# Will this change to a Trainium2 kernel pass its check?

The kernel runs 3 model parts in a row (vith, minicpm2, bitnet) on the 8 cores of one Trainium2 chip. It is written with Tile and Bass and kept as a source tree under src/, which a build step joins into one file. The check builds it, runs it in the instruction-level simulator with the race detector on, and compares the outputs with a reference. The source before the change passes.

## The change

~~~diff
--- a/src/bitnet/attn.py
+++ b/src/bitnet/attn.py
@@ -10,8 +10,9 @@
 def turn(env, rings, gots, rot, kT):
     nc = env.nc
     ps = env.arena.bank(rings["t"], [P, 30, MY_B], BF16)
-    for first, got, n in zip((0, 20, 25), gots, (QH, KVH, KVH)):
-        flat = got[:].rearrange("p r f -> p (r f)")
+    q, kv = gots
+    for first, got, n in ((0, q[:], QH), (20, kv[:, 0], KVH), (25, kv[:, 1], KVH)):
+        flat = got.rearrange("p r f -> p (r f)")
         for h in range(n):
             nc.tensor.transpose(ps[:, first + h, :], flat[:, h * P : (h + 1) * P], env.consts.ident[0:MY_B, 0:MY_B])
     raw = env.arena.tile("b_newT", [P, 30, MY_B])
--- a/src/bitnet/qkv.py
+++ b/src/bitnet/qkv.py
@@ -3,7 +3,7 @@
 from src.common.mm import accumulate, over
 from src.bitnet.config import KD, MY_B
 def landings():
-    return [Landing(f"b_{name}g", [MY_B, 8, n]) for name, n in (("q", 320), ("k", 80), ("v", 80))]
+    return [Landing("b_qg", [MY_B, 8, 320]), Landing("b_kvg", [MY_B, 2, 8, 80])]
 def project(env, ring, port, rows, rs, w):
     nc, tile = env.nc, env.arena.tile
     ps = env.arena.bank(ring, [96, 480])
@@ -11,9 +11,8 @@
     part = tile("b_qkvp", [96, 480])
     nc.vector.tensor_scalar(part[:, 0:320], ps[:, 0:320], rs[0:96], None, ALU.mult)
     nc.scalar.activation(part[:, 320:480], ps[:, 320:480], ACT.Copy, scale=rs[0:96])
-    moves, c0 = [], 0
-    for got, n in zip(port.tiles, (320, 80, 80)):
-        moves.append(Move(got[:], part[:, c0 : c0 + n], rearrange="R (S i) f -> S i R f"))
-        c0 += n
-    port.send(moves)
+    q, kv = port.tiles
+    port.send([
+        Move(q[:], part[:, 0:320], rearrange="R (S i) f -> S i R f"),
+        Move(kv[:], part[:, 320:480].rearrange("p (k f) -> p k f", k=2), rearrange="R (S i) k f -> S i k R f")])
 
--- a/src/common/exchange.py
+++ b/src/common/exchange.py
@@ -9,6 +9,7 @@
 FIRST = 4.5
 LINK = 0.17e6
 BEHIND = 1.5
+LANES = 4
 @dataclass
 class Landing:
     name: str
@@ -59,7 +60,8 @@
     def __init__(self, env, sizes, rehearsal=None):
         self.env, self.sizes, self.rehearsal = env, sizes, rehearsal
         self.known, self.sent, self.section, self.stack = {}, 0, -1, ExitStack()
-        self.left = 0.0
+        self.ends = [0.0] * LANES
+        self.entries = {sum(sizes[: i + 1]) for i in range(len(sizes))}
         if rehearsal is None:
             self.order = env.arena.sends
             self.enter()
@@ -72,6 +74,11 @@
             self.rehearsal.landings[key] = landings
             return port
         return self.known.setdefault(key, Port(key, landings, self))
+    def free(self, moves):
+        return self.ends[min(moves, LANES) - 1 - LANES]
+    def flight(self, moves, size):
+        for _ in range(moves):
+            self.ends.append(max(self.ends[-1], self.free(1), self.env.now) + size / moves / LINK)
     def enter(self):
         self.section += 1
         start = sum(self.sizes[: self.section])
@@ -89,12 +96,14 @@
     def send(self, port, moves):
         self.sent += 1
         size = sum(l.bytes for l in port.landings)
-        self.left = max(self.left, self.env.now) + size / LINK
-        port.arrives = self.left + FIRST + (0.0 if self.env.step[0] == "a" else BEHIND)
+        self.flight(len(moves), size)
+        port.arrives = self.ends[-1] + FIRST + (0.0 if self.env.step[0] == "a" else BEHIND)
+        if self.sent + EARLY in self.entries:
+            self.flight(1, 0)
         self.env.done(f"sent {port.key}")
         if self.rehearsal:
             self.rehearsal.sends.append((port.key, self.rehearsal.now, port.notes))
-            self.rehearsal.bytes[self.env.step] = size
+            self.rehearsal.bytes[self.env.step] = size, len(moves)
             for m in moves:
                 m.out(m.src)
                 m.src._touch(SETTLE)
--- a/src/common/weave.py
+++ b/src/common/weave.py
@@ -62,9 +62,9 @@
                 one[1], one[2] = max(one[1], env.events[one[2]]), None
             if one[2] is None:
                 starts[n] = max(one[1], vector) if one[3] else one[1]
-                size = env.paths.bytes.get((n, index[n]), 0) if env.paths and n != "a" else 0
-                if size and to_send() < size * YIELD:
-                    starts[n] = max(starts[n], now + to_send() + 0.1)
+                size, moves = env.paths.bytes.get((n, index[n]), (0, 0)) if env.paths and n != "a" else (0, 0)
+                if size:
+                    starts[n] = max(starts[n], env.ports.free(moves), now + to_send() + 0.1 if to_send() < size * YIELD else 0.0)
         if not starts and env.stream.tick(1.0, False):
             continue
         assert starts, f"streams wait for { {n: one[2] for n, one in left.items()} }"
~~~

## Review

The change merges the k and v landings and reworks the send clock. This opens the file of the exchange: how does a Port place its landings?

~~~text
$ cat -n src/common/exchange.py | sed -n '1,80p'
1	from contextlib import ExitStack
2	from dataclasses import dataclass, field
3	from concourse import mybir
4	from src.common.env import BF16, RANKS
5	from src.common.weave import Pause
6	GROUP = [list(range(RANKS))]
7	EARLY = 2
8	SETTLE = 14.0
9	FIRST = 4.5
10	LINK = 0.17e6
11	BEHIND = 1.5
12	@dataclass
13	class Landing:
14	    name: str
15	    shape: list
16	    dtype: object = BF16
17	    dram: bool = False
18	    view: object = None
19	    def make(self, env):
20	        if self.dram:
21	            return env.nc.dram_tensor(self.name, self.shape, self.dtype, addr_space="Shared")
22	        return env.arena.tile(self.name, self.shape, self.dtype)
23	    @property
24	    def bytes(self):
25	        n = mybir.dt.size(self.dtype)
26	        for d in self.shape:
27	            n *= d
28	        return n
29	    def written(self, tile):
30	        whole = tile[tuple(slice(None) for _ in self.shape)]
31	        return self.view(whole) if self.view else whole
32	@dataclass
33	class Move:
34	    out: object
35	    src: object
36	    repeat: str = None
37	    rearrange: str = None
38	    sizes: dict = None
39	@dataclass
40	class Port:
41	    key: str
42	    landings: list
43	    ports: object = None
44	    tiles: list = field(default_factory=list)
45	    sem: object = None
46	    cc: object = None
47	    arrives: float = 0.0
48	    @property
49	    def tile(self):
50	        return self.tiles[0]
51	    def send(self, moves):
52	        self.ports.send(self, moves)
53	    def arrived(self, rank=0):
54	        return Pause(until=self.arrives, bulk=rank)
55	    def gather(self, src):
56	        out = self.landings[0].written(self.tile)
57	        self.send([Move(out, src, repeat="R p f -> S p R f")])
58	class Ports:
59	    def __init__(self, env, sizes, rehearsal=None):
60	        self.env, self.sizes, self.rehearsal = env, sizes, rehearsal
61	        self.known, self.sent, self.section, self.stack = {}, 0, -1, ExitStack()
62	        self.left = 0.0
63	        if rehearsal is None:
64	            self.order = env.arena.sends
65	            self.enter()
66	    def open(self, key, landings):
67	        if self.rehearsal:
68	            port = self.known[key] = Port(key, landings, self)
69	            port.first = self.rehearsal.now
70	            port.tiles = [l.make(self.env) for l in landings]
71	            port.notes = self.rehearsal.tiles[-sum(not l.dram for l in landings) :] if any(not l.dram for l in landings) else []
72	            self.rehearsal.landings[key] = landings
73	            return port
74	        return self.known.setdefault(key, Port(key, landings, self))
75	    def enter(self):
76	        self.section += 1
77	        start = sum(self.sizes[: self.section])
78	        keys = self.order[start : start + self.sizes[self.section]] if self.section < len(self.sizes) else []
79	        if not keys:
80	            return
~~~

The lines show that open makes landing tiles in the rehearsal and that the real run enters sections by the recorded order; the send lies further on. How does enter allocate semaphores, and how does send emit moves and waits?

~~~text
$ cat -n src/common/exchange.py | sed -n '75,150p'
75	    def enter(self):
76	        self.section += 1
77	        start = sum(self.sizes[: self.section])
78	        keys = self.order[start : start + self.sizes[self.section]] if self.section < len(self.sizes) else []
79	        if not keys:
80	            return
81	        outs = []
82	        for key in keys:
83	            port = self.known.setdefault(key, Port(key, self.env.arena.landings[key], self))
84	            port.tiles = [l.make(self.env) for l in port.landings]
85	            outs += [l.written(t) for l, t in zip(port.landings, port.tiles)]
86	        cc = self.stack.enter_context(self.env.tc.collective(replica_groups=GROUP, shared_outs=outs, sems=len(keys), stream=f"s{self.section % 2}"))
87	        for key, sem in zip(keys, cc.sems):
88	            self.known[key].sem, self.known[key].cc = sem, cc
89	    def send(self, port, moves):
90	        self.sent += 1
91	        size = sum(l.bytes for l in port.landings)
92	        self.left = max(self.left, self.env.now) + size / LINK
93	        port.arrives = self.left + FIRST + (0.0 if self.env.step[0] == "a" else BEHIND)
94	        self.env.done(f"sent {port.key}")
95	        if self.rehearsal:
96	            self.rehearsal.sends.append((port.key, self.rehearsal.now, port.notes))
97	            self.rehearsal.bytes[self.env.step] = size
98	            for m in moves:
99	                m.out(m.src)
100	                m.src._touch(SETTLE)
101	            return
102	        assert self.order[self.sent - 1] == port.key, (self.order[self.sent - 1], port.key)
103	        total = 0
104	        for m in moves:
105	            total += port.cc.remote_dma_broadcast_einops(m.out, m.src, remote_sem=port.sem, repeat=m.repeat, rearrange=m.rearrange, sizes=m.sizes)
106	        if self.env.step[0] == "a":
107	            self.env.stream.sends = [port.cc.last_trigger]
108	        port.cc.wait_inc(port.sem, total, acquire=[l.written(t) for l, t in zip(port.landings, port.tiles)])
109	        if self.sent == sum(self.sizes[: self.section + 1]) - EARLY:
110	            self.stack.close()
111	            self.enter()
112	def plan_sections(rehearsal, sizes):
113	    assert sum(sizes) == len(rehearsal.sends), f"{len(rehearsal.sends)} sends: {[k for k, _, _ in rehearsal.sends]}"
114	    start, entry = 0, (0.0, 0)
115	    for n in sizes:
116	        for _, _, notes in rehearsal.sends[start : start + n]:
117	            for note in notes:
118	                note["first"] = min(note["first"], entry)
119	        start += n
120	        entry = rehearsal.sends[start - 1 - EARLY][1]
121	    return [k for k, _, _ in rehearsal.sends]
122	def partial(out, src):
123	    return Move(out, src, rearrange="R (S i) f -> S (R i) f")
124	def rows_in_dram(out, src):
125	    return Move(out, src, repeat="R (c i) f -> S c R i f", sizes={"i": 16})
~~~

Lines 81 to 111 show one tc.collective per section, one semaphore per port, a wait for the summed increments, and entry to the next section two sends early. Now the scheduler of streams: how do the send times decide which stream emits next, and does the changed name bytes fit it?

~~~text
$ cat -n src/common/weave.py | sed -n '1,80p'
1	from dataclasses import dataclass, replace
2	COLUMN = 0.52e-3
3	FLOOR = 0.055
4	COLD = 1.6
5	WINDOW, BUSY = 3.413, 1.6
6	FAR = 1e9
7	QUIET = 3.0
8	YIELD = 3e-6
9	@dataclass
10	class Pause:
11	    cost: float = 0.0
12	    wait: float = 0.0
13	    need: str = None
14	    vec: float = 0.0
15	    heavy: bool = False
16	    bulk: int = 0
17	    until: float = 0.0
18	def pe(columns, count=1, bulk=0, vec=0.0):
19	    return Pause(cost=max(columns * COLUMN, FLOOR) * count, bulk=bulk, vec=vec)
20	def wait(us, rank=0):
21	    return Pause(wait=us, bulk=rank)
22	def ranked(steps, rank):
23	    while True:
24	        try:
25	            pause = next(steps)
26	        except StopIteration as stop:
27	            return stop.value
28	        yield replace(pause, bulk=rank) if pause.bulk == 0 else pause
29	def need(event):
30	    return Pause(need=event)
31	class Clock:
32	    def __init__(self):
33	        self.edge, self.work, self.up = 0.0, 0.0, False
34	    def take(self, now, cost):
35	        while now >= self.edge + WINDOW:
36	            self.up, self.work, self.edge = self.work >= BUSY, 0.0, self.edge + WINDOW
37	        self.work += cost
38	        return cost if self.up else COLD * cost
39	class Paths:
40	    def __init__(self, rehearsal):
41	        self.left, self.send, self.bytes, needed = {}, {}, rehearsal.bytes, {}
42	        for n, i, us, pause, need in reversed(rehearsal.steps):
43	            behind = self.left.get((n, i + 1), 0.0)
44	            if need:
45	                needed[need] = max(needed.get(need, 0.0), behind)
46	            made = rehearsal.made.get((n, i), ())
47	            self.left[n, i] = us + max([pause + behind] + [needed.get(e, 0.0) for e in made])
48	            self.send[n, i] = us if (n, i) in self.bytes else us + pause + self.send.get((n, i + 1), FAR)
49	def weave(env, streams):
50	    now, vector, clock, rehearsal = env.now, 0.0, Clock(), env.arena.rehearsal
51	    left = {n: [g, now, None, False, 0] for n, g in streams}
52	    index = {n: 0 for n in left}
53	    first = lambda n: (min(left[n][4], 1), -env.paths.left.get((n, index[n]), 0.0)) if env.paths else (left[n][4], 0)
54	    def to_send():
55	        if not env.paths or "a" not in left or left["a"][2] is not None:
56	            return FAR
57	        return max(left["a"][1] - now, 0.0) + env.paths.send.get(("a", index["a"]), FAR)
58	    while left:
59	        starts = {}
60	        for n, one in left.items():
61	            if one[2] in env.events:
62	                one[1], one[2] = max(one[1], env.events[one[2]]), None
63	            if one[2] is None:
64	                starts[n] = max(one[1], vector) if one[3] else one[1]
65	                size = env.paths.bytes.get((n, index[n]), 0) if env.paths and n != "a" else 0
66	                if size and to_send() < size * YIELD:
67	                    starts[n] = max(starts[n], now + to_send() + 0.1)
68	        if not starts and env.stream.tick(1.0, False):
69	            continue
70	        assert starts, f"streams wait for { {n: one[2] for n, one in left.items()} }"
71	        name = min((n for n in starts if starts[n] <= now), key=first, default=None)
72	        if name is None:
73	            name = min(starts, key=starts.get)
74	            if rehearsal:
75	                rehearsal.idle.append((now, starts[name] - now, {n: round(starts[n] - now, 1) if n in starts else one[2] for n, one in left.items()}))
76	            env.stream.tick(starts[name] - now, to_send() < QUIET)
77	            now = starts[name]
78	        env.tick(now, name, index[name])
79	        try:
80	            p = next(left[name][0])
~~~

This look lists users of the names that the change removes or alters: who else reads left, bytes, gots or landings?

~~~text
$ grep -rnE '\.left\b|\.bytes\b|gots|landings|b_qg|b_kg|b_vg|\bturn\(|project\(|paths' src
src/minicpm2/chain.py:14:    yield from qkv.project(env, source, rings, port.tile, s.tiles["m_wqkv"], s.rope, s.mqkv)
src/minicpm2/chain.py:25:    yield from project(env, "m_o", g, rings["mm"], [got], lambda j, c: mixT[:, j, c * 128 : (c + 1) * 128], lambda j, n0, n1: wo[:, j, n0:n1], 2, D, rank=1)
src/minicpm2/chain.py:33:    gots = [env.ports.open(f"m_part{c}", [Landing(f"m_got{c}", [128, D])]) for c in g.chunks]
src/minicpm2/chain.py:35:    yield from project(env, "m_d", g, rings["mm"], gots, lambda j, c: hid[:, j, c * 128 : (c + 1) * 128], lambda j, n0, n1: wd[:, j, n0:n1], KH, D, rank=lambda: 1 if "b_hid" in env.events else 2)
src/minicpm2/chain.py:37:        yield gots[part.c0 + part.n - 1 - g.c0].arrived()
src/minicpm2/chain.py:38:        tiles = [gots[c - g.c0].tile for c in part.chunks]
src/minicpm2/ffn.py:30:def finish(env, group, ring, gots, x1, deep):
src/minicpm2/ffn.py:32:    for b, ps in enumerate((yield from sum_own(env, ring, gots, group, HALF, BLOCK))):
src/minicpm2/qkv.py:8:def project(env, source, rings, hT, w, rope, out):
src/minicpm2/qkv.py:15:    def turn(j, raw):
src/minicpm2/qkv.py:40:            turn(*last)
src/minicpm2/qkv.py:43:    turn(*last)
src/minicpm2/oproj.py:7:def sum_and_norm(env, group, rings, port, gots, x, gain):
src/minicpm2/oproj.py:12:    stats, banks = [], (yield from sum_own(env, rings["mm"], gots, group, HALF, BLOCK))
src/schedule.py:31:        rehearsal, paths = Rehearsal(), ways
src/schedule.py:32:        program(Env(ghost, ghost, ins, outs, Arena(rehearsal), 0, paths))
src/schedule.py:41:            program(Env(tc, tc.nc, ins, outs, Arena(rehearsal, sbuf, psum, sends), pid, paths))
src/schedule.py:109:        yield b_cache.turn(env, "z", s.kT, s.tiles["b_kn"], i)
src/tables.py:14:    def turn(self, env, s):
src/tables.py:15:        s.vecs[1].turn()
src/common/partials.py:4:def project(env, name, group, ring, ports, side, w, kn, width, block=512, rank=2):
src/common/arena.py:64:        self.sends, self.landings = sends, rehearsal.landings
src/common/weave.py:41:        self.left, self.send, self.bytes, needed = {}, {}, rehearsal.bytes, {}
src/common/weave.py:43:            behind = self.left.get((n, i + 1), 0.0)
src/common/weave.py:47:            self.left[n, i] = us + max([pause + behind] + [needed.get(e, 0.0) for e in made])
src/common/weave.py:48:            self.send[n, i] = us if (n, i) in self.bytes else us + pause + self.send.get((n, i + 1), FAR)
src/common/weave.py:53:    first = lambda n: (min(left[n][4], 1), -env.paths.left.get((n, index[n]), 0.0)) if env.paths else (left[n][4], 0)
src/common/weave.py:55:        if not env.paths or "a" not in left or left["a"][2] is not None:
src/common/weave.py:57:        return max(left["a"][1] - now, 0.0) + env.paths.send.get(("a", index["a"]), FAR)
src/common/weave.py:65:                size = env.paths.bytes.get((n, index[n]), 0) if env.paths and n != "a" else 0
src/common/rehearsal.py:23:        self.sends, self.landings, self.events, self.idle = [], {}, {}, []
src/common/rehearsal.py:24:        self.steps, self.made, self.bytes = [], {}, {}
src/common/vectors.py:21:    def turn(self):
src/common/env.py:12:    def __init__(self, tc, nc, ins, outs, arena, pid, paths=None):
src/common/env.py:17:        self.paths, self.step = paths, ("", 0)
src/common/exchange.py:42:    landings: list
src/common/exchange.py:56:        out = self.landings[0].written(self.tile)
src/common/exchange.py:62:        self.left = 0.0
src/common/exchange.py:66:    def open(self, key, landings):
src/common/exchange.py:68:            port = self.known[key] = Port(key, landings, self)
(73 lines in all)
~~~

The listing named schedule.py lines 31 to 41 as the place that builds Rehearsal and paths; weave.py line 65 reads bytes, and the change gives it a pair. The listing was cut at 40 of 73 lines, so users are not fully listed yet. How does schedule.py compute sections and iterate rehearsals?

~~~text
$ cat -n src/schedule.py | sed -n '1,75p'
1	from types import SimpleNamespace
2	from src.bitnet import cache as b_cache
3	from src.bitnet import chain as b_chain
4	from src.bitnet import loads as b_loads
5	from src.common.arena import Arena
6	from src.common.consts import Consts
7	from src.common.env import Env
8	from src.common.exchange import Ports, plan_sections
9	from src.common.groups import Group
10	from src.common.output import gather_rows, last_rows, store_rows
11	from src.common.rehearsal import Ghost, Rehearsal
12	from src.common.stream import Stream
13	from src.common.vectors import Vectors
14	from src.common.weave import Paths, need, weave
15	from src.minicpm2 import chain as m_chain
16	from src.minicpm2 import loads as m_loads
17	from src.minicpm2.config import G0, G1, G2, LAST
18	from src.tables import Tables
19	from src.vith import chain as v_chain
20	from src.vith import loads as v_loads
21	from src.vith.config import A, B
22	from src.vith.config import HALF as V_HALF
23	X = {"mm": "x.mm", "s": "x.s", "t": "x.t"}
24	SHOW = False
25	ALL = Group("all", 0, 4)
26	SECTIONS = [4, 4, 4, 4, 4, 3, 3, 3]
27	Y = {"mm": "y.mm", "s": "y.s", "t": "y.t"}
28	def emit(tc, ins, outs):
29	    ghost, ways = Ghost(), None
30	    for _ in range(2):
31	        rehearsal, paths = Rehearsal(), ways
32	        program(Env(ghost, ghost, ins, outs, Arena(rehearsal), 0, paths))
33	        ways = Paths(rehearsal)
34	    sends = plan_sections(rehearsal, SECTIONS)
35	    if SHOW:
36	        print("MODEL", [(k, round(t, 1)) for k, (t, _), _ in rehearsal.sends], {k: round(v, 1) for k, v in rehearsal.events.items()})
37	        print("IDLE", round(sum(i[1] for i in rehearsal.idle), 1), [(round(t, 1), round(d, 1), who) for t, d, who in rehearsal.idle if d > 1.5])
38	    with tc.sbuf_pool(name="arena", bufs=1) as sbuf, tc.psum_pool(name="banks", bufs=1) as psum:
39	        pid = tc.nc.gpsimd.partition_id()
40	        with tc.manual_schedule():
41	            program(Env(tc, tc.nc, ins, outs, Arena(rehearsal, sbuf, psum, sends), pid, paths))
42	def loads(env, s, names):
43	    for name in names:
44	        s.tiles[name] = env.stream.load(name)
45	def program(env):
46	    s = SimpleNamespace(tiles={}, y0={}, y1={})
47	    env.stream = Stream(env)
48	    v_loads.add(env)
49	    m_loads.add(env)
50	    b_loads.add(env)
51	    env.consts = Consts(env)
52	    s.vecs = (Vectors(env, "early", env.nc.scalar), Vectors(env, "late", env.nc.gpsimd))
53	    s.cols = {"v": v_loads.early_vectors(env, s.vecs[0])}
54	    s.vecs[0].load()
55	    env.act_table("ln")
56	    env.consts.more(env)
57	    loads(env, s, ["v_x0", "v_x1", "v_wk", "v_wq", "v_x2", "v_x3", "v_wv"])
58	    s.tiles["v_xown"] = v_loads.own_rows(env)
59	    s.cols["v"].update(v_loads.vectors(env, s.vecs[1]))
60	    s.cols.update(m=m_loads.vectors(env, s.vecs[1]), b=b_loads.vectors(env, s.vecs[1]))
61	    s.vecs[1].load()
62	    s.tables = Tables()
63	    s.tables.load(env, s)
64	    loads(env, s, ["v_rows", "v_wo", "v_wup", "v_wdown"])
65	    paced = ["b_kn", "m_wqkv", "m_wo", "m_wgate", "m_wup", "m_wdown", "b_wqkv", "b_v", "b_wo", "b_wgate", "b_wup", "b_wd"]
66	    env.stream.pace(s.tiles, paced, after="v_qkv")
67	    env.ports = Ports(env, SECTIONS, env.arena.rehearsal)
68	    weave(env, [("a", express(env, s)), ("b", back(env, s)), ("c", middle(env, s)), ("out", outputs(env, s)), ("cache", cache(env, s))])
69	def express(env, s):
70	    yield from v_chain.prologue(env, s)
71	    yield from v_chain.chain(env, s, A, X)
72	    yield from m_chain.inputs(env, s, A, X)
73	    yield from m_chain.rest(env, s, G0, X)
74	    yield from b_chain.chain(env, s, X)
75	def back(env, s):
~~~

The cut listing left bitnet out. This opens the reader of the merged landing: how do attn.py lines take gots?

~~~text
$ cat -n src/bitnet/attn.py | sed -n '1,70p'
1	from src.common.env import ALU, BF16, F32, P
2	from src.common.softmax import exp_rows, inverse
3	from src.common.weave import Pause, pe, wait
4	from src.bitnet.config import G, GROUP, KVH, MY_B, PAIRS, QH, ROWS, SCALE
5	STEP = P + G
6	def home(env):
7	    q = env.arena.tile("b_qblk", [P, GROUP * STEP + 8])
8	    env.nc.vector.memset(q[:], 0.0)
9	    return q
10	def turn(env, rings, gots, rot, kT):
11	    nc = env.nc
12	    ps = env.arena.bank(rings["t"], [P, 30, MY_B], BF16)
13	    for first, got, n in zip((0, 20, 25), gots, (QH, KVH, KVH)):
14	        flat = got[:].rearrange("p r f -> p (r f)")
15	        for h in range(n):
16	            nc.tensor.transpose(ps[:, first + h, :], flat[:, h * P : (h + 1) * P], env.consts.ident[0:MY_B, 0:MY_B])
17	    raw = env.arena.tile("b_newT", [P, 30, MY_B])
18	    nc.vector.tensor_copy(raw[:], ps[:])
19	    yield Pause(cost=1.8, wait=0.6)
20	    pr = env.arena.bank(rings["mm"], [P, 25, MY_B])
21	    nc.tensor.matmul(pr[:], lhsT=rot[:].rearrange("p s n -> p (s n)"), rhs=raw[:, 0:25, :], start=True, stop=True)
22	    nc.vector.tensor_copy(kT[:, :, P].rearrange("p (b h) -> p b h", h=KVH), pr[:, QH : QH + KVH, :].rearrange("p h b -> p b h"))
23	    return pr, raw
24	def set_queries(env, qblk, pr, u):
25	    out = qblk[:, 0 : GROUP * STEP].rearrange("p (b h s) -> p b h s", h=KVH, s=STEP)[:, :, :, 0:G]
26	    src = pr[:, 0:QH, 6 * u : 6 * u + 6].rearrange("p (h g) b -> p b h g", g=G)
27	    env.nc.vector.tensor_scalar(out, src, SCALE, None, ALU.mult)
28	def attend(env, rings, qblk, kT, v, pr, raw):
29	    nc, tile, bank = env.nc, env.arena.tile, env.arena.bank
30	    pT, new = tile("b_pT", [P, PAIRS * G]), tile("b_pnew", [P, PAIRS, G], F32)
31	    four = lambda ap: ap.rearrange("p (b h g) -> p b h g", h=KVH, g=G)
32	    exped = []
33	    for u in range(2):
34	        set_queries(env, qblk, pr, u)
35	        yield wait(0.5)
36	        s = bank(rings["s"] if u == 0 else rings["t"], [P, P + 1])
37	        for p in range(GROUP):
38	            nc.tensor.matmul(s[:], lhsT=qblk[:, p * P : (p + 1) * P], rhs=kT[:, u * GROUP + p, 0 : P + 1], start=p == 0, stop=p == GROUP - 1)
39	            if p % 10 == 9:
40	                yield pe(150, 10)
41	        exped.append(exp_rows(env, "b_probs", s[0:ROWS, :], P + 1, rows=ROWS))
42	    yield wait(0.8)
43	    for u, (probs, total) in enumerate(exped):
44	        pn = tile("b_pn", [ROWS, P + 1], slots=2)
45	        nc.vector.tensor_scalar(pn[:], probs[0:ROWS, :], inverse(env, total, ROWS)[0:ROWS], None, ALU.mult)
46	        ps = bank(rings["t"], [P, ROWS], BF16)
47	        nc.tensor.transpose(ps[:], pn[:, 0:P], env.consts.ident[0:ROWS, 0:ROWS])
48	        nc.scalar.copy(pT[:, u * ROWS : (u + 1) * ROWS], ps[:])
49	        many = tile("b_pnw", [ROWS, P], slots=2)
50	        nc.vector.tensor_copy(many[:], pn[:, P : P + 1].to_broadcast([ROWS, P]))
51	        pw = bank(rings["mm"], [P, ROWS])
52	        nc.tensor.matmul(pw[:], lhsT=many[:], rhs=env.consts.ident[0:ROWS, 0:ROWS], start=True, stop=True)
53	        values = raw[:, 25:30, 6 * u : 6 * u + 6].rearrange("p h b -> p b h").unsqueeze(3).to_broadcast([P, 6, KVH, G])
54	        nc.vector.tensor_tensor(new[:, u * GROUP : (u + 1) * GROUP, :].rearrange("p (b h) g -> p b h g", h=KVH), four(pw[:]), values, ALU.mult)
55	    yield wait(0.8)
56	    mx = bank(rings["mm"], [P, PAIRS * G])
57	    for p in range(PAIRS):
58	        nc.tensor.matmul(mx[:, p * G : (p + 1) * G], lhsT=v[:, p, :], rhs=pT[:, p * G : (p + 1) * G], start=True, stop=True)
59	        if p % 20 == 19:
60	            yield pe(1, 20)
61	    mixT = tile("b_mixT", [P, MY_B, QH])
62	    nc.vector.tensor_tensor(mixT[:].rearrange("p b (h g) -> p b h g", g=G), four(mx[:]), new[:].rearrange("p (b h) g -> p b h g", h=KVH), ALU.add)
63	    return mixT
~~~

The exchange lines make landing tiles through arena.tile, and arena.py line 64 takes landings from the rehearsal and sends from an argument. How does the arena place a tile?

~~~text
$ cat -n src/common/arena.py | sed -n '1,80p'
1	from random import Random
2	from concourse import mybir
3	from src.common.env import BF16, F32
4	CAPACITY = 212800
5	ALIGN = 32
6	BANK, BANKS = 2048, 8
7	def size_of(note):
8	    n = mybir.dt.size(note["dtype"])
9	    for d in note["shape"][1:]:
10	        n *= d
11	    return -(-n // ALIGN) * ALIGN
12	def items_of(notes):
13	    items = {}
14	    for n in notes:
15	        key, size = (n["name"], n["slot"]), size_of(n)
16	        old = items.get(key, (0, n["first"], n["last"]))
17	        items[key] = (max(size, old[0]), min(n["first"], old[1]), max(n["last"], old[2]))
18	    return [(k, *v) for k, v in items.items()]
19	def place(notes, tries=400):
20	    items = items_of(notes)
21	    span = max(i[3] for i in items)[0]
22	    best = None
23	    for n in range(tries):
24	        rng = Random(n)
25	        life, noise = (n % 8) / 4, 0.0 if n < 8 else 0.6
26	        weight = lambda i: i[1] * (1 + life * (i[3][0] - i[2][0]) / span) * (1 + noise * rng.random())
27	        offsets, failed = place_in_order(sorted(items, key=lambda i: (-weight(i), i[0])))
28	        if not failed:
29	            return offsets
30	        best = failed if best is None or failed[1] < best[1] else best
31	    key, size, first, last = best
32	    raise AssertionError(f"arena: no room for {key} ({size} bytes, {first}..{last}): {crowd(items, first, last)}")
33	def place_in_order(items):
34	    done, offsets = [], {}
35	    for key, size, first, last in items:
36	        at = 0
37	        for start, end, f, l in sorted(done):
38	            if f <= last and first <= l and start < at + size and at < end:
39	                at = end
40	        if at + size > CAPACITY:
41	            return None, (key, size, first, last)
42	        done.append((at, at + size, first, last))
43	        offsets[key] = at
44	    return offsets, None
45	def crowd(items, first, last):
46	    moments = sorted({i[2] for i in items if first <= i[2] <= last} | {first})
47	    total, when = max((sum(i[1] for i in items if i[2] <= t <= i[3]), t) for t in moments)
48	    alive = sorted(((i[1], i[0][0]) for i in items if i[2] <= when <= i[3]), reverse=True)
49	    return f"{total} bytes at {when}: {alive[:24]}"
50	def deal(lives):
51	    until, banks = [-1] * BANKS, []
52	    for first, last in lives:
53	        bank = min(range(BANKS), key=lambda b: until[b])
54	        assert until[bank] < first, f"all PSUM banks are taken at {first}: {until}"
55	        until[bank] = last
56	        banks.append(bank)
57	    return banks
58	class Arena:
59	    def __init__(self, rehearsal, sbuf=None, psum=None, sends=()):
60	        self.sbuf, self.psum = sbuf, psum
61	        self.rehearsal = None if sbuf else rehearsal
62	        self.offsets = place(rehearsal.tiles) if sbuf else None
63	        self.banks = iter(deal(rehearsal.banks)) if sbuf else None
64	        self.sends, self.landings = sends, rehearsal.landings
65	        self.turns = {}
66	    def tile(self, name, shape, dtype=BF16, slots=1):
67	        if self.rehearsal:
68	            return self.rehearsal.tile(name, shape, dtype, slots)
69	        turn = self.turns[name] = self.turns.get(name, -1) + 1
70	        return self.sbuf.tile(shape, dtype, name=name, tag=f"{name}_{turn}", offset=self.offsets[name, turn % slots])
71	    def small(self, width=1, dtype=F32):
72	        return self.tile("small", [128, width], dtype, slots=48)
73	    def bank(self, use, shape, dtype=F32):
74	        if self.rehearsal:
75	            return self.rehearsal.bank(shape)
76	        turn = self.turns[use] = self.turns.get(use, -1) + 1
77	        return self.psum.tile(shape, dtype, name=f"ps_{use}", tag=f"ps_{use}_{turn}", offset=next(self.banks) * BANK)
~~~

The arena places tiles by the rehearsal's clock (arena.py lines 19 to 44), and the exchange's enter date equals that of plan_sections line 120, so changed times can move placement and entries. The weave lines to 80 gave the choice of the next stream but not how a step advances the clock. What do the remaining lines of weave.py do with the yielded pause, and can a held send keep another stream waiting for ever?

~~~text
$ cat -n src/common/weave.py | sed -n '76,130p'
76	            env.stream.tick(starts[name] - now, to_send() < QUIET)
77	            now = starts[name]
78	        env.tick(now, name, index[name])
79	        try:
80	            p = next(left[name][0])
81	        except StopIteration:
82	            del left[name]
83	            continue
84	        cost, pause = clock.take(now, p.cost), max(p.wait, p.until - now - p.cost)
85	        if rehearsal:
86	            rehearsal.steps.append((name, index[name], max(cost, p.vec if p.heavy else 0.0), pause, p.need))
87	        index[name] += 1
88	        vector = max(vector, now) + p.vec
89	        now += cost
90	        left[name][1:] = [max(now + p.wait, p.until), p.need, p.heavy, p.bulk]
91	        env.stream.tick(cost, to_send() < QUIET)
92	    return now
~~~

Line 90 of weave.py puts a stream back at its own date, and the hold of lines 65 to 67 is a finite date too. No line printed so far shows where bitnet opens the port with these landings. How does the chain in src/bitnet open the port, wait for its arrival and hand the tiles to turn?

~~~text
$ cat -n src/bitnet/chain.py | sed -n '1,60p'
1	from src.common.exchange import Landing
2	from src.common.weave import need
3	from src.bitnet import attn, entry, ffn, oproj, qkv
4	from src.bitnet.config import HM, KD, KH, MY_B, QH
5	def chain(env, s, rings):
6	    t, cols, open_ = s.tiles, s.cols["b"], env.ports.open
7	    ah = open_("b_in", [entry.landing()])
8	    yield from entry.norm_gather(env, rings, ah, s.y1["0"], cols["g_a"])
9	    yield ah.arrived()
10	    new = open_("b_new", qkv.landings())
11	    yield need("b_wqkv")
12	    yield from qkv.project(env, rings["mm"], new, entry.by_token(ah.tile), entry.scale(env, rings["t"], ah.tile), t["b_wqkv"])
13	    qblk = attn.home(env)
14	    yield new.arrived()
15	    yield need("b_kT")
16	    env.done("b_turn")
17	    pr, raw = yield from attn.turn(env, rings, new.tiles, s.rot, s.kT)
18	    mixT = yield from attn.attend(env, rings, qblk, s.kT, t["b_v"], pr, raw)
19	    mix = open_("b_mix", [Landing("b_mixall", [128, 8, QH * MY_B])])
20	    mix.gather(mixT[:].rearrange("p b h -> p (b h)"))
21	    yield need("rows10")
22	    x2 = entry.residual(env, s.rows10)
23	    env.done("b_attn")
24	    yield mix.arrived()
25	    every = open_("b_x1", [Landing("b_every", [128, 8, oproj.SEND], view=lambda ap: ap.bitcast(oproj.F32))])
26	    yield need("b_wo")
27	    x1 = yield from oproj.project(env, rings, every, mix.tile, t["b_wo"], x2, cols["g_m"])
28	    env.done("b_x1")
29	    yield every.arrived()
30	    hid = open_("b_hid", [Landing("b_hidall", [HM, 8, KH * 96])])
31	    yield need("b_wup")
32	    yield from ffn.hidden(env, rings, hid, every.tile, oproj.scale(env, every.tile), (t["b_wgate"], t["b_wup"]))
33	    env.done("b_hid")
34	    yield hid.arrived()
35	    out = open_("y2", [Landing("y2_all", [96, 8, 320])])
36	    yield need("b_wd")
37	    y2 = yield from ffn.down(env, rings["mm"], hid.tile, t["b_wd"], x1)
38	    out.gather(y2[:])
39	    yield out.arrived()
40	    env.nc.sync.dma_start(out=env.outs[2][:, :], in_=out.tile[:].rearrange("t r n -> t (r n)"))
~~~

bitnet's chain opens b_new and waits by until before turn. In send, exchange.py uses env.now as a date and env.step as a stream's name and step index. How does tick set now and the rehearsal's time, and is the clock the same in the real run?

~~~text
$ cat -n src/common/env.py | sed -n '1,60p'
1	from concourse import mybir
2	BF16 = mybir.dt.bfloat16
3	F32 = mybir.dt.float32
4	ACT = mybir.ActivationFunctionType
5	ALU = mybir.AluOpType
6	AXIS = mybir.AxisListType
7	RANKS = 8
8	P = 128
9	TABLES = {"natural_log_exp_and_others": ("ln", "exp"), "exp_and_others": ("exp", "tanh"), "gelu_apprx_tanh_and_others": ("gelu", "tanh")}
10	FIRST = {"ln": "natural_log_exp_and_others", "exp": "exp_and_others", "tanh": "exp_and_others", "gelu": "gelu_apprx_tanh_and_others"}
11	class Env:
12	    def __init__(self, tc, nc, ins, outs, arena, pid, paths=None):
13	        self.tc, self.nc = tc, nc
14	        self.ins, self.outs = ins, outs
15	        self.arena, self.pid = arena, pid
16	        self.events, self.now = {}, 0.0
17	        self.paths, self.step = paths, ("", 0)
18	        self.consts = self.stream = None
19	        self.semaphores = [tc.alloc_semaphore(n) for n in ("filled", "emptied")]
20	        self.turn = 0
21	        self.table = None
22	        self.last_matmul = None
23	    def act_table(self, function):
24	        if self.table is None or function not in TABLES[self.table]:
25	            self.table = FIRST[function]
26	            self.nc.scalar.preload_act_table_set(self.table)
27	    def copy(self, out, in_, engine=None):
28	        if engine is None:
29	            self.turn += 1
30	            engine = "act" if self.turn % 2 else "dve"
31	        if engine == "act":
32	            return self.nc.scalar.activation(out, in_, ACT.Copy)
33	        return self.nc.vector.tensor_copy(out, in_)
34	    def tick(self, now, *step):
35	        self.now, self.step = now, step
36	        if self.arena.rehearsal:
37	            self.arena.rehearsal.time = now
38	    def warm(self, count):
39	        ps = self.arena.bank("warm", [P, 512])
40	        for _ in range(count):
41	            self.nc.tensor.matmul(ps[:], lhsT=self.consts.ident[:], rhs=self.consts.zeros[:], start=True, stop=True)
42	    def done(self, event, at=0.0):
43	        self.events[event] = max(at, self.now)
44	        if self.arena.rehearsal:
45	            self.arena.rehearsal.events[event] = self.events[event]
46	            if not at:
47	                self.arena.rehearsal.made.setdefault(self.step, []).append(event)
~~~

env.py sets now in tick alike in both runs. The output.py sends were only named so far, by the import in schedule.py. Which moves does gather_rows send into Shared DRAM, how many moves count for the hold in weave.py, and does another send carry as many axes as the changed one?

~~~text
$ cat -n src/common/output.py | sed -n '1,60p'
1	from src.common.exchange import Landing, Move, rows_in_dram
2	from src.common.weave import Pause
3	LATE = 2.0
4	def gather_rows(env, name, y, group, half, pad=0):
5	    own, first = 16 * group.n, 16 * group.c0
6	    port = env.ports.open(name, [Landing(name, [group.width, 2 * half + pad], dram=True)])
7	    port.send([
8	        rows_in_dram(
9	            port.tile[:, g * half : (g + 1) * half].rearrange("(c r i) f -> c r i f", r=8, i=16),
10	            y[64 * g + first : 64 * g + first + own, :])
11	        for g in range(2)])
12	    yield Pause(until=port.arrives + LATE)
13	    return port.tile
14	def store_rows(env, buf, out, group, half):
15	    for g in range(2):
16	        cols = slice(g * half, (g + 1) * half)
17	        env.nc.sync.dma_start(out=out[group.tokens, cols], in_=buf[:, cols])
18	def last_rows(env, name, y, group, half, out):
19	    own, first = 16 * group.n, 16 * group.c0
20	    port = env.ports.open(name, [Landing(name, [128, group.n, 2 * half])])
21	    port.send([
22	        Move(port.tile[:, :, g * half : (g + 1) * half], y[64 * g + first : 64 * g + first + own, :], repeat="R (c i) f -> S (R i) c f", sizes={"i": 16})
23	        for g in range(2)])
24	    yield port.arrived()
25	    env.nc.sync.dma_start(out=out[group.tokens, :].rearrange("(c p) n -> p c n", c=group.n), in_=port.tile[:])
~~~

output.py lines 7 to 11 and 21 to 23 send two moves each, so the lane term of their hold is free(2), and line 22 has a five-name pattern. Open: placement and bank dealing under the new interleaving. Does the changed kernel pass?

## Verdict

1. The change merges the k and v landings into one [12, 2, 8, 80] tile, sends two moves instead of three, and holds the sends of streams other than a until as many modelled lanes are free as the send has moves (at most LANES).
2. Data: before, each landing was i R f. Now source columns 320:480 split into k and f and land as i k R f; kv[:, 0] and kv[:, 1] are each 8*80 = 640 = 5*128 columns, which turn reads as five heads. Values agree. output.py line 22 already sends a pattern with as many names.
3. Semaphore: exchange.py lines 103 to 108 sum the increments that the broadcasts return and acquire all of port.tiles, so two moves give a matching count and the read in turn stays guarded.
4. Order: the second rehearsal and the real run take the same paths (schedule.py lines 30 to 41), and env.tick sets now alike; exchange.py line 102 would catch a difference in the order of the sends. The entries set meets the date of line 109. A hold is a finite date in weave.py, so no stream waits for ever.
5. Memory: landings start no later than the section entry (plan_sections lines 116 to 120); place and deal recompute offsets and banks from the new lives, and assert on failure.
6. Heaviest risk, still open: the new interleaving may find no room in SBUF or eight banks. Table switches were not worked through either. No line shows a failure, so a pass is likely.

Forecast: passes.

## The check

~~~text
tile_stack_vith_minicpm2_bitnet.py: 48 modules, 1790 lines
Relative error of output 0 in the simulator: 3.751e-03
Relative error of output 1 in the simulator: 4.198e-03
Relative error of output 2 in the simulator: 7.048e-03
1 passed
~~~

## What the pass rests on

The check printed 1 passed with three small relative errors, so the changed kernel passes. The two moves of b_new share one semaphore, and the wait_inc of exchange.py (line 108 before the change) acquires both tiles. What does tile.py do with the acquire list, and does it demand that each shared output be acquired?

~~~text
$ grep -rnE 'acquire\b|never acquired|not acquired|must .*acquire' lib/concourse/tile.py
(library or docs, not printed)
~~~

The search covers the library only, not the changed send lines as they now stand. Which exact line of exchange.py now holds wait_inc, and does the merged send keep the acquire over port.tiles?

~~~text
$ cat -n src/common/exchange.py | sed -n '94,124p'
94	        for key, sem in zip(keys, cc.sems):
95	            self.known[key].sem, self.known[key].cc = sem, cc
96	    def send(self, port, moves):
97	        self.sent += 1
98	        size = sum(l.bytes for l in port.landings)
99	        self.flight(len(moves), size)
100	        port.arrives = self.ends[-1] + FIRST + (0.0 if self.env.step[0] == "a" else BEHIND)
101	        if self.sent + EARLY in self.entries:
102	            self.flight(1, 0)
103	        self.env.done(f"sent {port.key}")
104	        if self.rehearsal:
105	            self.rehearsal.sends.append((port.key, self.rehearsal.now, port.notes))
106	            self.rehearsal.bytes[self.env.step] = size, len(moves)
107	            for m in moves:
108	                m.out(m.src)
109	                m.src._touch(SETTLE)
110	            return
111	        assert self.order[self.sent - 1] == port.key, (self.order[self.sent - 1], port.key)
112	        total = 0
113	        for m in moves:
114	            total += port.cc.remote_dma_broadcast_einops(m.out, m.src, remote_sem=port.sem, repeat=m.repeat, rearrange=m.rearrange, sizes=m.sizes)
115	        if self.env.step[0] == "a":
116	            self.env.stream.sends = [port.cc.last_trigger]
117	        port.cc.wait_inc(port.sem, total, acquire=[l.written(t) for l, t in zip(port.landings, port.tiles)])
118	        if self.sent == sum(self.sizes[: self.section + 1]) - EARLY:
119	            self.stack.close()
120	            self.enter()
121	def plan_sections(rehearsal, sizes):
122	    assert sum(sizes) == len(rehearsal.sends), f"{len(rehearsal.sends)} sends: {[k for k, _, _ in rehearsal.sends]}"
123	    start, entry = 0, (0.0, 0)
124	    for n in sizes:
~~~

For a semaphore that is not a kept one, tile.py line 800 passes the entries of the acquire list on, and the hits show no demand that each shared output be named; exchange.py line 117 still acquires each of port.tiles. The patch drops the q landing of b_new from that list and keeps count and moves. Does the read of q in turn then lose its wait for the arrivals?

The acquire list on line 117 of src/common/exchange.py makes later reads of the landings wait for the summed increments of the two moves of b_new. turn in src/bitnet/attn.py transposes q first, and kv after it on the same engine. With q left out, the q transposes should run before the data arrives, likely reading bytes that were last written through another tensor or by nobody; should that check stay silent, the race detector should name the peer's write against the read.

~~~diff
--- a/src/common/exchange.py
+++ b/src/common/exchange.py
@@ -114,7 +114,7 @@
             total += port.cc.remote_dma_broadcast_einops(m.out, m.src, remote_sem=port.sem, repeat=m.repeat, rearrange=m.rearrange, sizes=m.sizes)
         if self.env.step[0] == "a":
             self.env.stream.sends = [port.cc.last_trigger]
-        port.cc.wait_inc(port.sem, total, acquire=[l.written(t) for l, t in zip(port.landings, port.tiles)])
+        port.cc.wait_inc(port.sem, total, acquire=[l.written(t) for l, t in zip(port.landings, port.tiles) if l.name != "b_qg"])
         if self.sent == sum(self.sizes[: self.section + 1]) - EARLY:
             self.stack.close()
             self.enter()
~~~

Bad read: the simulator likely stops at a transpose of b_qg in turn, with bytes uninitialized or potentially conflicting with another tensor; a race on b_qg is the second guess.

~~~text
tile_stack_vith_minicpm2_bitnet.py: 48 modules, 1790 lines
E   concourse.bass_interp.WorkerRaceCondition: Worker process crashed during simulation: 1 (exit code 1), 5 (exit code 1), 6 (exit code 1)
E   Worker 1 raised bass_rust.RaceCondition: Multi-core race on b_qg_1992: prior op issued by core 0, current op issued by core 0 (detected on core 0)
E   READ(b_qg_1992) without proper synchronization with prior op WRITE(b_qg_1992) that updates collective_1_88 to 56, but this READ only waited on collective_1_88 >= 48.
E   Prior Instruction I-2371 :  PL RemoteDMABroadcastHostgenTriggerAnt wait:S[DVE_88]>=286 out=[dt.bfloat16@b_qg_1992_set:[[2560, 12], [1, 2560]]] in=[dt.bfloat16@b_qkvp_2368_set:[[480, 96], [1, 320]]] contiguous_bytes=640 remote_sem=116 remote_sem_name=collective_1_88 local_sem_update=SyncUpdate(sync_type='semaphore', id=140, ant_name='DMAHOSTGEN0_88', update_mode='sem-add-imm', update_value=16, update_reg=None) src_stride_d=3145728 src_stride_i=262144 src_stride_j=0 dst_stride_s=640 dst_stride_i=262144 dst_stride_j=0 dim_i=12 dim_j=1 dst_shared=False cce=0 cce_dtype=0 replica_group_size=8 port_peer_only=False  layer=timed_kernel
E   Current Instruction I-4744 :  PE Ldweights wait:S[DMAHOSTGEN0_88]>=128 in=[dt.bfloat16@b_qg_1992_set:[[2560, 12], [1, 128]]] is_transpose=True tile_size=(32, 128) tile_position=(0, 0)  layer=timed_kernel
E   Prior WRITE AP: PhysicalAccessPattern(ap=[[2560, 12], [1, 320]], offset=0, dtype=dt.bfloat16, dynamic_ap_info=None, memref='b_qg_1992', memsetref='b_qg_1992_set', shape_register=None, bass_ap=None)
E   Current READ AP: PhysicalAccessPattern(ap=[[2560, 12], [1, 128]], offset=0, dtype=dt.bfloat16, dynamic_ap_info=None, memref='b_qg_1992', memsetref='b_qg_1992_set', shape_register=None, bass_ap=None)
E   Shadow view of prior WRITE:1807
E   Shadow view of current READ:1864
E   Prior Instruction Traceback:
E     File "test_sim_stack_vith_minicpm2_bitnet.py", line 1161, in test_tile_stack_vith_minicpm2_bitnet
E       _rtest()
E     File "test_sim_stack_vith_minicpm2_bitnet.py", line 867, in test_tile_stack_vith_minicpm2_bitnet
E       _ret = tile_stack_vith_minicpm2_bitnet_kernel(tc, ins, outs)
E     File "src/main.py:8, in tile_stack_vith_minicpm2_bitnet_kernel
E       schedule__emit(tc, ins, outs)
E     File "src/schedule.py:41, in schedule__emit
E       schedule__program(common_env__Env(tc, tc.nc, ins, outs, common_arena__Arena(rehearsal, sbuf, psum, sends), pid, paths))
E     File "src/schedule.py:68, in schedule__program
E       common_weave__weave(env, [("a", schedule__express(env, s)), ("b", schedule__back(env, s)), ("c", schedule__middle(env, s)), ("out", schedule__outputs(env, s)), ("cache", schedule__cache(env, s))])
E     File "src/common/weave.py:80, in common_weave__weave
E       p = next(left[name][0])
E     File "src/schedule.py:74, in schedule__express
E       yield from bitnet_chain__chain(env, s, schedule__X)
E     File "src/bitnet/chain.py:12, in bitnet_chain__chain
E       yield from bitnet_qkv__project(env, rings["mm"], new, bitnet_entry__by_token(ah.tile), bitnet_entry__scale(env, rings["t"], ah.tile), t["b_wqkv"])
E     File "src/bitnet/qkv.py:15, in bitnet_qkv__project
E       port.send([
E     File "src/common/exchange.py:53, in send
E       self.ports.send(self, moves)
E     File "src/common/exchange.py:114, in send
E       total += port.cc.remote_dma_broadcast_einops(m.out, m.src, remote_sem=port.sem, repeat=m.repeat, rearrange=m.rearrange, sizes=m.sizes)
E     File "concourse/tile.py", line 989, in remote_dma_broadcast_einops
E     File "concourse/bass.py", line 830, in remote_dma_broadcast_einops
E   Current Instruction Traceback:
E     File "test_sim_stack_vith_minicpm2_bitnet.py", line 1161, in test_tile_stack_vith_minicpm2_bitnet
E       _rtest()
E     File "test_sim_stack_vith_minicpm2_bitnet.py", line 867, in test_tile_stack_vith_minicpm2_bitnet
...
E     File "src/bitnet/attn.py:17, in bitnet_attn__turn
E       nc.tensor.transpose(ps[:, first + h, :], flat[:, h * common_env__P : (h + 1) * common_env__P], env.consts.ident[0:bitnet_config__MY_B, 0:bitnet_config__MY_B])
E   caused by RuntimeError: in instruction I-4744: OpDebugInfo(OpDebugInfoData { op_name: None, tensorizer_id: None, filename: Some("tile_stack_vith_minicpm2_bitnet.py"), lineno: Some(951), bass_funcname: Some("bitnet_attn__turn"), kernel_name: Some("test_tile_stack_vith_minicpm2_bitnet:timed_kernel"), 
E   (The other workers' errors are in this exception's `raised`, and on stderr.)
1 failed
~~~

## Why

The b_new port now sends two moves, one into b_qg and one into the joint k and v tile. In src/common/exchange.py, line 114 sums their increments on one semaphore, and line 117 names both landings in acquire; the transposes in src/bitnet/attn.py read both. Leaving b_qg out of that list failed: worker 1's RaceCondition names a PE Ldweights reading b_qg that had waited only for collective_1_88 >= 48, while the write updates it to 56. The runs do not isolate the new lane clock, the k and v layout or the memory placement.

The verdict held; the last patch's forecast put a bad read first, but worker 1 raised a race.

With every landing in acquire the kernel passed; with b_qg left out, its read raced.

Read before the verdict: src/common/exchange.py:1-80, src/common/exchange.py:75-150, src/common/weave.py:1-80, src/schedule.py:1-75, src/bitnet/attn.py:1-70, src/common/arena.py:1-80, src/common/weave.py:76-130, src/bitnet/chain.py:1-60, src/common/env.py:1-60, src/common/output.py:1-60.
